# Will this change to a Trainium2 kernel pass its check?

The kernel runs 4 model parts in a row (aimv2, gmlpb, mamba370, rnnt) on the 8 cores of one Trainium2 chip. It is written with Tile and Bass and kept as a source tree under src/, which a build step joins into one file. The check builds it, runs it in the instruction-level simulator with the race detector on, and compares the outputs with a reference. The source before the change passes.

## The change

~~~diff
--- a/src/common/exchange.py
+++ b/src/common/exchange.py
@@ -20,4 +20,14 @@
                     cc.remote_dma(place(rank), src, remote_sem=sem, pid=peer.peer_pid, routing_id=peer.peer_routing_id, dma_engine_mask=peer.peer_dma_mask)
                 if rank == 0:
                     cc.wait_inc(sem, len(parts) * ENGINES, acquire=[buffer])
+def diag(k, name, src):
+    buf = [k.nc.dram_tensor(f"{name}{r}", [16, 16], k[src].dtype) for r in range(8)]
+    with k.tc.collective(replica_groups=CORES, shared_outs=[b[:, :] for b in buf], sems=8) as cc:
+        for arm in k.tc.SwitchCoreId([mybir.EngineType.Pool], n=128):
+            rank = arm.logical % 8
+            peer = get_cc_xor_peer_info(arm.logical, rank, node_id_4=arm.node_id_4)
+            cc.remote_dma(buf[rank][:, :], k[src][0:16, 0:16], remote_sem=cc.sems[rank], pid=peer.peer_pid, routing_id=peer.peer_routing_id, dma_engine_mask=peer.peer_dma_mask)
+            if rank == 0:
+                for r in range(8):
+                    cc.wait_inc(cc.sems[r], 16 if r < 4 else 8, acquire=[buf[r][:, :]])
 
--- a/src/schedule.py
+++ b/src/schedule.py
@@ -28,6 +28,7 @@
     exchange.send(k, (k["recv1a"][:], k["send1a"][:], turn), (k["recv1b"][:], k["send1b"][:], turn))
     dense(k)
     exchange.send(k, (k["recv2"][0:ABC], k["gvn"][:].rearrange("p (s f) -> p s f", s=8), "R t S f -> S t R f"))
+    exchange.diag(k, "d2", "gvn")
     spatial(k)
     exchange.send(k, *[(k[f"recv3_{q}"][:], k[f"send3_{q}"][:], "R f S t -> S f R t") for q in range(2)])
     dense_out(k)
~~~

## Review

The change adds exchange.diag, which sends a 16 by 16 corner of gvn to eight DRAM buffers and waits 16 or 8 per semaphore. What does exchange.py define for send, ENGINES and CORES, and how does its existing wait count relate to its sends?

~~~text
$ cat -n src/common/exchange.py | sed -n '1,60p'
1	from concourse import mybir
2	from concourse.replica_groups import get_cc_xor_peer_info
3	CORES = [list(range(8))]
4	ENGINES = 4 * 16 + 4 * 8
5	def send(k, *moves):
6	    with k.tc.collective(replica_groups=CORES, shared_outs=[m[0] for m in moves], sems=len(moves)) as cc:
7	        for sem, (out, src, pattern) in zip(cc.sems, moves):
8	            pattern, *sizes = pattern.split(";")
9	            how = "rearrange" if "S" in pattern.split("->")[0] else "repeat"
10	            sizes = {name: int(n) for name, n in (s.split("=") for s in sizes)}
11	            count = cc.remote_dma_broadcast_einops(out, src, remote_sem=sem, sizes=sizes or None, **{how: pattern})
12	            cc.wait_inc(sem, count, acquire=[out])
13	def to_first(k, *sets):
14	    with k.tc.collective(replica_groups=CORES, shared_outs=[s[0] for s in sets], sems=len(sets), stream="outputs", alternate_barrier_sems=True) as cc:
15	        for arm in k.tc.SwitchCoreId([mybir.EngineType.Pool], n=128):
16	            rank = arm.logical % 8
17	            peer = get_cc_xor_peer_info(arm.logical, rank, node_id_4=arm.node_id_4)
18	            for sem, (buffer, parts) in zip(cc.sems, sets):
19	                for place, src in parts:
20	                    cc.remote_dma(place(rank), src, remote_sem=sem, pid=peer.peer_pid, routing_id=peer.peer_routing_id, dma_engine_mask=peer.peer_dma_mask)
21	                if rank == 0:
22	                    cc.wait_inc(sem, len(parts) * ENGINES, acquire=[buffer])
~~~

The change places the new exchange between the send of gvn to recv2 and the spatial phase. What surrounds that point in schedule.py?

~~~text
$ cat -n src/schedule.py | sed -n '1,60p'
1	from src.aimv2 import loads as aimv2_loads
2	from src.aimv2.attention import attention
3	from src.aimv2.dense import dense
4	from src.common import exchange, outputs
5	from src.common.dims import ABC
6	from src.gmlpb import loads as gmlpb_loads
7	from src.gmlpb.dense_out import dense_out
8	from src.gmlpb.spatial import spatial
9	from src.mamba370 import loads as mamba_loads
10	from src.mamba370.sequence import sequence
11	from src.rnnt.last import last
12	from src.rnnt import loads as rnnt_loads
13	LOADS = [*gmlpb_loads.POSITION, *aimv2_loads.FIRST, *mamba_loads.W_IN, gmlpb_loads.W_OUT[0], *aimv2_loads.DOWN[0], *gmlpb_loads.W_IN,
14	         gmlpb_loads.W_OUT[1], *aimv2_loads.DOWN[1][:2], *mamba_loads.W_OUT, aimv2_loads.DOWN[1][2], *rnnt_loads.GATES[2:], *rnnt_loads.GATES[:2],
15	         *rnnt_loads.DENSE]
16	SLOT = [*range(14), 1,
17	        0, 2, 3,
18	        14,
19	        4, 5, 6,
20	        7, 0, 2,
21	        8, 9, 10,
22	        13, 11,
23	        2, 12, 7, 14,
24	        1, 8, 0, 3, 9]
25	def run(k):
26	    attention(k)
27	    turn = "R e S t -> S e R t"
28	    exchange.send(k, (k["recv1a"][:], k["send1a"][:], turn), (k["recv1b"][:], k["send1b"][:], turn))
29	    dense(k)
30	    exchange.send(k, (k["recv2"][0:ABC], k["gvn"][:].rearrange("p (s f) -> p s f", s=8), "R t S f -> S t R f"))
31	    spatial(k)
32	    exchange.send(k, *[(k[f"recv3_{q}"][:], k[f"send3_{q}"][:], "R f S t -> S f R t") for q in range(2)])
33	    dense_out(k)
34	    exchange.send(k, (k["recv4"][:], k["send4"][:], "R p q l -> S p R q l"))
35	    arrived = k.nc.gpsimd.tensor_copy(k["ghalf"][0:1, 0:1], k["recv4"][0:1, 0, 0, 0:1])
36	    early = outputs.gather_early(k, arrived)
37	    sequence(k)
38	    part = lambda i: (k[f"recv5_{i}"][:], k[f"send5_{i}"][:], "R p S q l -> S p R q l")
39	    exchange.send(k, part(0), part(1))
40	    arrived = k.nc.gpsimd.tensor_copy(k["ghalf"][0:1, 1:2], k["recv5_1"][0:1, 0, 0, 0:1])
41	    with k.tc.issue_after(arrived.ins):
42	        exchange.send(k, part(2), part(3))
43	    outputs.store_early(k, *early)
44	    last(k)
45	    outputs.late(k, arrived)
~~~

Both files answer it: to_first at lines 13 to 22 of exchange.py waits once per semaphore on rank 0 for 96 per part, and diag splits this into 16 and 8 per sender. The call tc.collective with a stream and alternate sets remains to be found. Where are it, remote_dma and wait_inc defined?

~~~text
$ grep -rnE 'def (collective|remote_dma|wait_inc|_?get_dma_mask_from_physical|dma_engine_bitmask[a-z0-9_]*|logical_to_physical_core_id|ultra_logical_to_physical_nc|SwitchCoreId|collective_wait_slots)\(|^class TileCollectiveContext' lib/concourse
(library or docs, not printed)
~~~

Hazards opened so far are the per-sender count of 16 or 8, the eight semaphores and the lifetime of gvn. The grep placed the Tile collective at tile.py line 2266. What does it do with shared outputs, semaphore count and the stream key, and what orders two collectives?

~~~text
$ cat -n lib/concourse/tile.py | sed -n '2266,2345p'
(library or docs, not printed)
~~~

Beside it stands TileCollectiveContext at tile.py line 603. What does its own description say of waits and acquires?

~~~text
$ cat -n lib/concourse/tile.py | sed -n '603,682p'
(library or docs, not printed)
~~~

The wait_inc method lies at tile.py line 727. How does it treat several waits of different value in different arms?

~~~text
$ cat -n lib/concourse/tile.py | sed -n '683,762p'
(library or docs, not printed)
~~~

The collective takes its semaphores as slots of a ring, and arms may announce different totals, padded at the join. How large is the ring, and what happens when eight slots are taken?

~~~text
$ cat -n lib/concourse/tile.py | sed -n '2345,2424p'
(library or docs, not printed)
~~~

The size of the ring remains open. How is the ring of collective semaphore slots sized in tile.py?

~~~text
$ grep -rnE 'collective_sem|COLLECTIVE_SEM|ring of collective|num_slots|collective slots' lib/concourse/tile.py
(library or docs, not printed)
~~~

tile.py lines 1478 and 2112 show a ring of 8 slots by default, and eight are taken here. The slot ring is sized and checked at tile.py lines 2112 to 2151. When eight slots are taken from a ring of eight beginning at any position, does it wrap, grow or refuse?

~~~text
$ cat -n lib/concourse/tile.py | sed -n '2095,2174p'
(library or docs, not printed)
~~~

Eight of eight slots wrap in the ring without refusal. Lines 2363 to 2367 of tile.py require alternating barrier sets when the body does not tie every core to every other; diag has all cores send to one and omits it. Which code detects or refuses that?

~~~text
$ grep -rnE 'alternate_barrier|SETS_IN_TURN|does not tie|tie every|CollectiveDivergence\(|counts? (for|toward).*barrier' lib/concourse
(library or docs, not printed)
~~~

The ready signal's waits and the barrier's threshold come after tile.py line 2424. What exactly is signalled, by whom is it waited for, and at what value?

~~~text
$ cat -n lib/concourse/tile.py | sed -n '2424,2503p'
(library or docs, not printed)
~~~

Successive collectives on one key, without alternation and without an entry, share one monotonic barrier set, and diag ends with no arrival on cores 1 to 7. The token of a collective is chosen at tile.py lines 1985 to 2003, where a check on mixed use of alternation stands. Does any build check refuse a non-alternating collective whose body leaves cores untied?

~~~text
$ cat -n lib/concourse/tile.py | sed -n '1950,2029p'
(library or docs, not printed)
~~~

The mixed-use check at tile.py line 1996 concerns a later entry, so these lines showed no refusal of an untied body. The barrier hazard stays open and weighs most. What does the check report for the changed kernel?

## Verdict

1. The change puts a collective between the recv2 and recv3 sends: each core sends a corner of gvn to core 0, and rank 0 alone waits.
2. Entry barrier: tile.py 2363 to 2367 require alternate_barrier_sems when a body does not tie every core to every other. By lines 618 to 621, collectives that follow one another with equal groups, stream and flag use common barrier semaphores (with the flag, a pair of sets used alternately), except those kept by an entry. exchange.py line 14 gives the flag and its own stream for to_first; diag gives neither.
3. Before, recv2 and recv3 exchanges tied all cores through their arrivals. Now core 1 has no arrival in diag, so it can pass its own barrier and issue the recv3 ready signal while core 2 still lacks core 3's diag signal. Core 1's second increment can then meet core 2's diag wait. No line read orders them: this fires as a semaphore race.
4. Counts: each sender has its own slot, and 16 times 4 plus 8 times 4 equals the 96 of line 4. That logical cores 0 to 3 share core 0's die is likely, but no line showed it; a wrong count would race or hang.
5. Slots: eight fit the default ring of eight (tile.py 1478, 2112), and so would be taken without a refusal by the ring. Different totals in arms are padded at the join (756 to 760).
6. Source gvn: without local_sem Tile tracks the send (633 to 634), so its later overwrite likely waits. No build refusal was found, though the search was not complete.

Forecast: semaphore race.

## The check

~~~text
tile_stack_aimv2_gmlpb_mamba370_rnnt.py: 52 modules, 2225 lines
E   concourse.bass_interp.WorkerRaceCondition: Worker process crashed during simulation: 1 (exit code 1), 2 (exit code 1), 3 (exit code 1), 4 (exit code 1), 5 (exit code 1), 6 (exit code 1), 7 (exit code 1), 8 (exit code 1)
E   Worker 1 raised bass_rust.SemaphoreRace: Pool (I-2425) waits for semaphore $255 monotonic_255 >= 48, which can be met by core 7 (I-2418) (incremented it to 34), core 5 (I-2418) (incremented it to 36), core 1 (I-2418) (incremented it to 38), core 2 (I-2418) (incremented it to 40), core 4 (I-2418) (incremented it to 42), core 6 (I-2418) (incremented it to 44), core 0 (I-2418) (incremented it to 46), core 3 (I-2418) (incremented it to 48) and also by core 2 (I-2418) (incremented it to 40), core 4 (I-2418) (incremented it to 42), core 6 (I-2418) (incremented it to 44), core 0 (I-2418) (incremented it to 46), core 3 (I-2418) (incremented it to 48), core 1 (I-2857) (incremented it to 50), core 5 (I-2857) (incremented it to 52), core 3 (I-2857) (incremented it to 54): on hardware the wait may pass after either.
E   (The other workers' errors are in this exception's `raised`, and on stderr.)
1 failed
~~~

## Finding the cause

The check reports a SemaphoreRace on $255 monotonic_255 at 48: five I-2418 signals and the I-2857 signals of cores 1, 5 and 3 can also meet the wait. Line 1917 of tile.py treats alternation without a stream specially. What does that line decide for a collective on the default stream?

~~~text
$ cat -n lib/concourse/tile.py | sed -n '1853,1932p'
(library or docs, not printed)
~~~

The message names I-2418 and I-2857 as signals of the same barrier semaphore. Which other instructions and waits does check.log attach to them?

~~~text
$ grep -rnE 'SemaphoreRace|I-2418|I-2857|I-2425' check.log
31:bass_rust.SemaphoreRace: core 5 (I-2857) increments semaphore 255:monotonic_255 from 50 to 52 and is ordered neither after Pool (I-2434)'s wait for it >= 48 nor after core 7 (I-2418) (incremented it to 34), core 5 (I-2418) (incremented it to 36), core 1 (I-2418) (incremented it to 38), core 2 (I-2418) (incremented i
45:bass_rust.SemaphoreRace: Pool (I-2422) waits for semaphore $255 monotonic_255 >= 48, which can be met by core 7 (I-2418) (incremented it to 34), core 5 (I-2418) (incremented it to 36), core 1 (I-2418) (incremented it to 38), core 2 (I-2418) (incremented it to 40), core 4 (I-2418) (incremented it to 42), core 6 (I-24
59:bass_rust.SemaphoreRace: Pool (I-2435) waits for semaphore $255 monotonic_255 >= 48, which can be met by core 7 (I-2418) (incremented it to 34), core 5 (I-2418) (incremented it to 36), core 1 (I-2418) (incremented it to 38), core 2 (I-2418) (incremented it to 40), core 4 (I-2418) (incremented it to 42), core 6 (I-24
73:bass_rust.SemaphoreRace: Pool (I-2421) waits for semaphore $255 monotonic_255 >= 48, which can be met by core 7 (I-2418) (incremented it to 34), core 5 (I-2418) (incremented it to 36), core 1 (I-2418) (incremented it to 38), core 2 (I-2418) (incremented it to 40), core 4 (I-2418) (incremented it to 42), core 6 (I-24
87:bass_rust.SemaphoreRace: Pool (I-2425) waits for semaphore $255 monotonic_255 >= 48, which can be met by core 7 (I-2418) (incremented it to 34), core 5 (I-2418) (incremented it to 36), core 1 (I-2418) (incremented it to 38), core 2 (I-2418) (incremented it to 40), core 4 (I-2418) (incremented it to 42), core 6 (I-24
103:bass_rust.SemaphoreRace: core 1 (I-2857) increments semaphore 255:monotonic_255 from 50 to 52 and is ordered neither after Pool (I-2436)'s wait for it >= 48 nor after core 7 (I-2418) (incremented it to 34), core 5 (I-2418) (incremented it to 36), core 1 (I-2418) (incremented it to 38), core 2 (I-2418) (incremented 
117:bass_rust.SemaphoreRace: Pool (I-2423) waits for semaphore $255 monotonic_255 >= 48, which can be met by core 7 (I-2418) (incremented it to 34), core 5 (I-2418) (incremented it to 36), core 1 (I-2418) (incremented it to 38), core 2 (I-2418) (incremented it to 40), core 4 (I-2418) (incremented it to 42), core 6 (I-2
133:bass_rust.SemaphoreRace: core 1 (I-2857) increments semaphore 255:monotonic_255 from 50 to 52 and is ordered neither after Pool (I-2424)'s wait for it >= 48 nor after core 5 (I-2418) (incremented it to 34), core 7 (I-2418) (incremented it to 36), core 1 (I-2418) (incremented it to 38), core 2 (I-2418) (incremented 
148:E   Worker 1 raised bass_rust.SemaphoreRace: Pool (I-2425) waits for semaphore $255 monotonic_255 >= 48, which can be met by core 7 (I-2418) (incremented it to 34), core 5 (I-2418) (incremented it to 36), core 1 (I-2418) (incremented it to 38), core 2 (I-2418) (incremented it to 40), core 4 (I-2418) (incremented it
~~~

By tile.py line 1860, each key of groups and stream holds one barrier set, or two with alternate_barrier_sems. The rest of the wait_inc text follows tile.py line 762.

~~~text
$ cat -n lib/concourse/tile.py | sed -n '760,800p'
(library or docs, not printed)
~~~

The lines from 1853 on showed that alternation gives a key of its own per stream, with two sets. Line 14 of exchange.py already uses such sets in the stream outputs. Does the check pass when diag uses that stream and its alternating sets?

The message names Pool's wait for semaphore 255, monotonic_255, at 48. It can be met by the I-2418 signals of all eight cores, or by some of them together with I-2857 signals of cores 1, 5 and 3. Each signal adds 2, so eight take the count from 32 to 48. I-2418 is likely diag's ready signal and I-2857 that of the recv3 exchange. diag, added in exchange.py, sends from each core to core 0 and waits on rank 0 alone, so a core without arrivals may issue the next signal while another core still awaits diag's barrier. The new call to tc.collective lacks alternate_barrier_sems=True, which tile.py lines 2363 to 2367 ask for with such a body, so it shares the set of the sends around it.

~~~diff
--- a/src/common/exchange.py
+++ b/src/common/exchange.py
@@ -22,7 +22,7 @@
                     cc.wait_inc(sem, len(parts) * ENGINES, acquire=[buffer])
 def diag(k, name, src):
     buf = [k.nc.dram_tensor(f"{name}{r}", [16, 16], k[src].dtype) for r in range(8)]
-    with k.tc.collective(replica_groups=CORES, shared_outs=[b[:, :] for b in buf], sems=8) as cc:
+    with k.tc.collective(replica_groups=CORES, shared_outs=[b[:, :] for b in buf], sems=8, stream="outputs", alternate_barrier_sems=True) as cc:
         for arm in k.tc.SwitchCoreId([mybir.EngineType.Pool], n=128):
             rank = arm.logical % 8
             peer = get_cc_xor_peer_info(arm.logical, rank, node_id_4=arm.node_id_4)
~~~

The kernel likely passes. diag leaves monotonic_255 to the all-to-all sends and takes the alternating sets of the stream outputs, so no later signal can complete its barrier wait. The remaining risk is the count of 16 or 8 per sender, which rests on a die mapping that no line showed.

~~~text
tile_stack_aimv2_gmlpb_mamba370_rnnt.py: 52 modules, 2225 lines
Relative error of output 0 in the simulator: 3.362e-03
Relative error of output 1 in the simulator: 5.265e-03
Relative error of output 2 in the simulator: 7.131e-03
Relative error of output 3 in the simulator: 8.382e-03
1 passed
~~~

## Why

In src/common/exchange.py, diag has every core send to core 0, and rank 0 alone announces arrivals. Its collective had neither a stream nor alternate_barrier_sems, so it shared barrier semaphore monotonic_255 with the exchange.send calls around it in src/schedule.py. A core without arrivals could signal for the next exchange while another still awaited diag's barrier. The check raised SemaphoreRace: Pool's wait for >= 48 can be met by I-2418 of all eight cores, or by five of them with I-2857 of cores 1, 5 and 3. I-2418 is likely diag's signal, I-2857 the recv3 exchange's. The patch set stream="outputs" and alternate_barrier_sems=True together and passed; the runs do not isolate either. In these runs, all-to-one sends failed on the all-to-all sends' barrier semaphore and held in stream "outputs" with alternating sets, as in to_first.

Read before the verdict: src/common/exchange.py:1-60, src/schedule.py:1-60, lib/concourse/tile.py:2266-2345, lib/concourse/tile.py:603-682, lib/concourse/tile.py:683-762, lib/concourse/tile.py:2345-2424, lib/concourse/tile.py:2095-2174, lib/concourse/tile.py:2424-2503, lib/concourse/tile.py:1950-2029.
